# Will this change to a Trainium2 kernel pass its check?

The kernel runs 3 model parts in a row (persimmon, moonl, qwen317) on the 8 cores of one Trainium2 chip. It is written with Tile and Bass and kept as a source tree under src/, which a build step joins into one file. The check builds it, runs it in the instruction-level simulator with the race detector on, and compares the outputs with a reference. The source before the change passes.

## The change

~~~diff
--- a/src/common/attend.py
+++ b/src/common/attend.py
@@ -115,8 +115,12 @@
         for k in range(2):
             last = pe.matmul(bank.f32, slot.t[:, 128 * k : 128 * k + 128], view.out_weights(k, cut), start=k == 0, stop=k == 1)
         slot.free = self.read = job.P.tick(last)
-        hold(job.act, slot.free)
-        bank.free = job.A.tick(job.act.activation(out[:, cut], bank.f32, Act.Copy))
+        if banks is self.late_banks and n % 2:
+            hold(job.dve, slot.free)
+            bank.free = job.V.tick(job.dve.tensor_copy(out[:, cut], bank.f32))
+        else:
+            hold(job.act, slot.free)
+            bank.free = job.A.tick(job.act.activation(out[:, cut], bank.f32, Act.Copy))
         self.copies.append(bank.free)
         if n == view.chunks - 1:
             copies, self.copies = self.copies, []
--- a/src/common/norms.py
+++ b/src/common/norms.py
@@ -20,4 +20,13 @@
     hold(dve, last)
     last = V.tick(dve.bn_aggr(room[:, 24:26], room[:, : 6 * len(parts)]))
     return room[:, 24:25], room[:, 26:27], inverse_root(job, room[:, 26:27], room[:, 25:26], 1.0, eps, last)
+def layer_stats_on_act(job, x, n, eps, room, junk, arrived):
+    act, A = job.act, job.A
+    hold(act, *arrived)
+    last = A.tick(act.activation(junk, x, Act.Identity, accum_out=room[:, 0:1]))
+    hold(act, last)
+    last = A.tick(act.mul(room[:, 1:2], room[:, 0:1], -1.0 / n))
+    hold(act, last)
+    last = A.tick(act.activation(junk, x, Act.Square, bias=room[:, 1:2], accum_out=room[:, 2:3]))
+    return room[:, 1:2], room[:, 3:4], inverse_root(job, room[:, 3:4], room[:, 2:3], 1.0 / n, eps, last)
 
--- a/src/moonl/plan.py
+++ b/src/moonl/plan.py
@@ -45,7 +45,7 @@
     put("angles2", (128, 2, 5, 32), BF16, 211104, (1, 7))
     put("odd_flag", (128, 1), F32, 211744, (0, 8))
     put("qrT", (128, 5, 128), BF16, 122880, (7, 8))
-    put("wide_angles", (128, 5, 128), BF16, 176896, (7, 7))
+    put("wide_angles", (128, 2, 5, 128), BF16, 176896, (5, 7))
     put("latp", (128, 3, 5, 128), BF16, 173056, (7, 7))
     put("qt", (128, 384), F32, 135424, (7, 7))
     put("qx", (128, 384), F32, 136960, (7, 7))
--- a/src/moonl/project.py
+++ b/src/moonl/project.py
@@ -3,21 +3,23 @@
 from src.common.tables import swap
 from src.moonl.config import BLOCKS, HALVES, HEADS, LATENT_BLOCKS, PLAIN, SCALE, TILES
 Op, Act = mybir.AluOpType, mybir.ActivationFunctionType
+def widen_angles(job):
+    m, pool = job.mem, job.pool
+    job.touch(m.angles2, m.wide_angles)
+    hold(pool, *job.angle2_marks)
+    for j in range(2):
+        for part in range(4):
+            dst = m.wide_angles[:, j, :, 32 * part : 32 * part + 32]
+            sign = -1.0 if j == 1 and part % 2 == 0 else 1.0
+            job.widened = job.G.tick(pool.tensor_scalar(dst, m.angles2[:, j], sign, None, Op.mult))
 def turn_tables(job, bank, after):
-    m, pool, pe, act = job.mem, job.pool, job.pe, job.act
-    job.touch(m.turn2_0, m.turn2_1, m.angles2, m.wide_angles, m.table16, bank.pair)
-    hold(pool, *job.angle2_marks, *after)
+    m, pe, act = job.mem, job.pe, job.act
+    job.touch(m.turn2_0, m.turn2_1, m.wide_angles, m.table16, bank.pair)
     for j, table in enumerate((m.turn2_0, m.turn2_1)):
-        for part in range(4):
-            dst = m.wide_angles[:, :, 32 * part : 32 * part + 32]
-            sign = -1.0 if j == 1 and part % 2 == 0 else 1.0
-            widened = job.G.tick(pool.tensor_scalar(dst, m.angles2[:, j], sign, None, Op.mult))
-        hold(pe, widened, bank.free)
+        hold(pe, job.widened, bank.free)
         for t in range(TILES):
-            last = pe.transpose(bank.b16[:, 128 * t : 128 * t + 128], m.wide_angles[:, t, :], job.ident)
-        flipped = job.P.tick(last)
-        hold(pool, flipped)
-        hold(act, flipped)
+            last = pe.transpose(bank.b16[:, 128 * t : 128 * t + 128], m.wide_angles[:, j, t, :], job.ident)
+        hold(act, job.P.tick(last), *after)
         src = bank.b16[:, : 128 * TILES].rearrange("p (t i) -> p t i", t=TILES)
         bank.free = job.turn2_ready = job.A.tick(act.activation(table[:], src, Act.Copy, scale=SCALE))
 class Projection:
@@ -70,18 +72,22 @@
         self.turned = V.tick(dve.tensor_tensor(flat(m.qrT), m.qt[:, :width], m.qx[:, :width], Op.add))
         self.note("qr", half, self.turned)
         return full
-    def keys_values(self, half):
-        job, m, pe, dve, act = self.job, self.job.mem, self.job.pe, self.job.dve, self.job.act
-        latent, tiles = getattr(m, f"latent{half}"), HALVES[half]
-        part, width = slice(tiles[0], tiles[-1] + 1), 128 * len(tiles)
-        job.touch(m.wlift, m.knT, m.krT, m.v2, m.latp)
+    def arrange(self, half):
+        job, m, dve, tiles = self.job, self.job.mem, self.job.dve, HALVES[half]
+        latent, part = getattr(m, f"latent{half}"), slice(tiles[0], tiles[-1] + 1)
+        job.touch(m.krT, m.latp)
         by_tile = lambda ap: ap.rearrange("p t (r i) -> p r t i", r=8)
         for k in range(LATENT_BLOCKS + 1):
             dst = m.latp[:, k, part, :] if k < LATENT_BLOCKS else m.krT[:, part, :]
             moved = dve.tensor_copy(by_tile(dst), latent[:, :, k, :].rearrange("p r (t i) -> p r t i", i=16))
-        moved = job.V.tick(moved)
-        self.note("kr", half, moved)
-        hold(pe, job.wlift_mark, moved)
+        self.moved = job.V.tick(moved)
+        self.note("kr", half, self.moved)
+        job.result([latent], [self.moved])
+    def keys_values(self, half):
+        job, m, pe, dve, act, tiles = self.job, self.job.mem, self.job.pe, self.job.dve, self.job.act, HALVES[half]
+        part, width = slice(tiles[0], tiles[-1] + 1), 128 * len(tiles)
+        job.touch(m.wlift, m.knT, m.v2, m.latp)
+        hold(pe, job.wlift_mark, self.moved)
         source = lambda k: m.latp[:, k, part, :].rearrange("p t c -> p (t c)")
         for h in range(HEADS):
             bank, full = self.columns(half, lambda k: m.wlift[:, k, 256 * h : 256 * h + PLAIN], LATENT_BLOCKS, source)
@@ -99,5 +105,5 @@
             full = job.P.tick(last)
             hold(dve, full)
             bank.free = self.marks["v"][t] = job.V.tick(dve.tensor_copy(m.v2[:, t, :], bank.f32[:, :256]))
-        return full, moved
+        return full
 
--- a/src/persimmon/norm_in.py
+++ b/src/persimmon/norm_in.py
@@ -1,18 +1,24 @@
 from concourse import mybir
-from src.common.norms import layer_stats
+from src.common.norms import layer_stats, layer_stats_on_act
 from src.common.order import hold
-from src.persimmon.config import BLOCKS, EPS
+from src.persimmon.config import BLOCKS, EPS, WIDTH
 Op, Act = mybir.AluOpType, mybir.ActivationFunctionType
 def columns(job):
     m = job.mem
     job.touch(m.norm_cols16, m.norm_cols)
     hold(job.dve, *job.norm_cols_marks)
     job.norm_cols_ready = job.V.tick(job.dve.tensor_copy(m.norm_cols[:], m.norm_cols16[:]))
-def norm_tile(job, t):
+def norm_tile(job, t, on_act=False):
     m, dve = job.mem, job.dve
+    x = m.x[:, t, :]
+    if on_act:
+        job.touch(m.room4, m.norm_junk)
+        less, scale, ready = layer_stats_on_act(job, x, WIDTH, EPS, m.room4, m.norm_junk[:], [job.x_marks[t], job.room4_read])
+        hold(dve, ready)
+        job.room4_read = normed = job.V.tick(dve.tensor_scalar(x, x, less, scale, Op.add, Op.mult))
+        return normed
     job.touch(m.room)
     hold(dve, job.x_marks[t])
-    x = m.x[:, t, :]
     mean, scale, ready = layer_stats(job, [x[:, 512 * i : 512 * i + 512] for i in range(4)], EPS, m.room)
     hold(dve, ready)
     return job.V.tick(dve.tensor_scalar(x, x, mean, scale, Op.subtract, Op.mult))
--- a/src/persimmon/opening.py
+++ b/src/persimmon/opening.py
@@ -6,6 +6,7 @@
 from src.persimmon.rotate import tables as turn_tables
 GROUPS = {0: ((0,), 2), 1: ((1, 2), 2), 3: ((3, 4, 5), 4)}
 NORMS = {0: (1, 2), 1: (3,), 2: (4, 5)}
+ON_ACT = (2, 4)
 class Opening:
     def __init__(self, job, vectors):
         m = self.mem = job.mem
@@ -21,6 +22,7 @@
         self.own = [plan.load_own_rows(job, half, ()) for half in range(2)]
         self.flip_banks, job.v_marks, job.qkT_marks = m.ring(4, 5, 6, 7), [None] * 6, [None] * 6
         self.rotation, self.sets, self.full = Rotation(job), {}, {}
+        job.room4_read = None
     def banks(self, t):
         return self.mem.banks[2 * (t % 2)], self.mem.banks[2 * (t % 2) + 1]
     def begin(self, t):
@@ -41,13 +43,13 @@
             self.full[t] = project(job, t, flipped[t], *self.banks(t))
             if t == 0:
                 for later in NORMS[0]:
-                    normed[later] = norm_in.norm_tile(job, later)
+                    normed[later] = norm_in.norm_tile(job, later, later in ON_ACT)
                 spread_rows(job, self.rows.landed(), (m.banks[2], m.banks[3]))
                 turn_tables(job)
                 continue
             self.begin(t - 1)
             for later in NORMS.get(t, ()):
-                normed[later] = norm_in.norm_tile(job, later)
+                normed[later] = norm_in.norm_tile(job, later, later in ON_ACT)
             self.finish(t - 1)
             if t >= 2:
                 self.flip(t - 2)
--- a/src/persimmon/plan.py
+++ b/src/persimmon/plan.py
@@ -38,6 +38,8 @@
     put("norm_cols16", (128, 2, 16), BF16, 179968, (0, 0))
     put("norm_cols", (128, 2, 16), F32, 180032, (0, 0))
     put("qkv_bias", (128, 768), BF16, 190720, (0, 0))
+    put("norm_junk", (128, 2048), BF16, 173056, (0, 0))
+    put("room4", (128, 4), F32, 177152, (0, 0))
     put("table32", (128, 560), F32, 181248, (0, 0))
     put("vec_rows", (128, 128), BF16, 183488, (0, 0))
     put("res0", (48, 2048), F32, 156672, (1, 5))
@@ -65,13 +67,13 @@
     tile = lambda t: load(m.x[:, t, :], x[128 * t : 128 * t + 128, :])
     job.x_marks = [tile(0)]
     cols = [load(m.norm_cols16[:, j, :], ins[f"persimmon_{n}"].rearrange("(p k) -> p k", k=16)) for j, n in enumerate(("g_a", "b_a"))]
-    job.x_marks += [tile(1), tile(2)]
-    job.norm_cols_marks, job.wqkv_marks = cols, [[] for _ in range(4)]
-    for part in range(4):
+    job.norm_cols_marks, job.wqkv_marks = cols, [[], []]
+    for part in range(2):
         for j, n in enumerate("qkv"):
             w = ins[f"persimmon_w_{n}"].rearrange("(p k) c -> p k c", k=16)
-            ks = slice(4 * part, 4 * part + 4)
+            ks = slice(8 * part, 8 * part + 8)
             job.wqkv_marks[part].append(load(m.wqkv[:, j, ks, :], w[:, ks, :]))
+        job.x_marks.append(tile(part + 1))
     job.x_marks += [tile(t) for t in range(3, 6)]
 def load_rows(job, batch):
     m, ins, at = job.mem, job.ins, 0
--- a/src/persimmon/qkv.py
+++ b/src/persimmon/qkv.py
@@ -6,8 +6,8 @@
     hold(pe, qk_bank.free, v_bank.free)
     for k in range(BLOCKS):
         hold(pe, flipped[k])
-        if k % 4 == 0:
-            hold(pe, *job.wqkv_marks[k // 4])
+        if k % 8 == 0:
+            hold(pe, *job.wqkv_marks[k // 8])
         rows, first, last = m.hT[:, k, 128 * t : 128 * t + 128], k == 0, k == BLOCKS - 1
         pe.matmul(qk_bank.f32, rows, m.wqkv[:, 0:2, k, :], start=first, stop=last)
         end = pe.matmul(v_bank.f32[:, :256], rows, m.wqkv[:, 2, k, :], start=first, stop=last)
--- a/src/schedule.py
+++ b/src/schedule.py
@@ -40,10 +40,10 @@
         own, steps = persimmon_opening(job)
     with x.block([*(r[:] for r in received), m.gathered0[:], m.gathered1[:]], sends=8):
         for t in range(6):
-            with job.section():
-                if t == 5:
+            if t == 4:
+                with job.section():
+                    advance(steps, 1)
                     p_middle.flip_half(job, 0, normed, (m.banks[0], m.banks[1]))
-            if t == 5:
                 x.gather(m.gathered0[:], m.flipped0[:])
             with job.section():
                 if t == 3:
@@ -55,13 +55,13 @@
         assert next(steps, None) is None
         up = p_mlp.Up(job)
         with job.section():
-            up.blocks(0, range(0, 2))
+            up.blocks(0, range(0, 1))
             normed = p_middle.norm_rows(job, 1, own[1], m.ring(6, 7))
-            up.blocks(0, range(2, 5))
+            up.blocks(0, range(1, 4))
             p_middle.flip_half(job, 1, normed, (m.banks[4], m.banks[5]))
         x.gather(m.gathered1[:], m.flipped1[:])
         with job.section():
-            up.blocks(0, range(5, 8))
+            up.blocks(0, range(4, 8))
         with job.section():
             raised = up.blocks(1, range(8))
             m_plan.load_gate_up(job, [raised])
@@ -85,6 +85,8 @@
         for t in range(6):
             rows = sender(job)(t)
             with job.section():
+                if t == 3:
+                    m_project.widen_angles(job)
                 if t == 4:
                     normed = enter_moonl(job, 0)
                 copies, lowered = p_mlp.down(job, t, rows, banks, (job.up_ready, *job.wdn_marks))
@@ -104,9 +106,10 @@
         x.gather(m.latent0[:], lat[:])
         with job.section():
             job.result([m.tokens0], [projection.queries(0)])
+            projection.arrange(0)
             normed = enter_moonl(job, 1)
         with job.section():
-            job.result([m.latent0], projection.keys_values(0))
+            projection.keys_values(0)
             own, flipped = m_enter.flip(job, 1, m.entry_normed, normed, "moonl_g_a", flips)
         x.gather(m.tokens1[:], own[:])
         attention = m_attention.begin(job, projection.marks)
@@ -119,9 +122,9 @@
         with job.section():
             advance(steps, 2)
             projection.banks, projection.swap_banks = m.ring(0, 1, 7), m.ring(4)
-            read = projection.queries(1)
-            full, moved = projection.keys_values(1)
-            job.result([m.tokens1, m.latent1], [read, full, moved])
+            job.result([m.tokens1], [projection.queries(1)])
+            projection.arrange(1)
+            full = projection.keys_values(1)
             q_plan.load_weights(job, [full])
             q_plan.load_small(job, [full])
             q_prepare.tables(job)
~~~

## Review

The diff moves flip_half and the first gather in src/schedule.py, splits keys_values into arrange and keys_values, and moves widen_angles into a down section. This look asks in which order sections, gathers and blocks stand around those hunks, and what each section holds before the change.

~~~text
$ cat -n src/schedule.py | sed -n '28,107p'
28	    m = job.mem
29	    opening = p_opening.Opening(job, p_plan.VECTORS + m_plan.VECTORS + q_plan.VECTORS)
30	    projected = opening.projections()
31	    m_plan.load_projections(job, [projected])
32	    steps = p_attention.begin(job).tiles(range(6), sender(job))
33	    advance(steps, 3)
34	    opening.close(m.banks[7])
35	    return opening.own, steps
36	def persimmon_attention_up(job):
37	    m, x = job.mem, job.exchange
38	    received = numbered(m, "recv", range(6))
39	    with job.section():
40	        own, steps = persimmon_opening(job)
41	    with x.block([*(r[:] for r in received), m.gathered0[:], m.gathered1[:]], sends=8):
42	        for t in range(6):
43	            with job.section():
44	                if t == 5:
45	                    p_middle.flip_half(job, 0, normed, (m.banks[0], m.banks[1]))
46	            if t == 5:
47	                x.gather(m.gathered0[:], m.flipped0[:])
48	            with job.section():
49	                if t == 3:
50	                    advance(steps, 3)
51	                    normed = p_middle.norm_rows(job, 0, own[0], m.ring(0, 1, 7))
52	                _, rows, copies = finish(steps)
53	                job.result([rows], copies)
54	            x.scatter(received[t][:], rows[:])
55	        assert next(steps, None) is None
56	        up = p_mlp.Up(job)
57	        with job.section():
58	            up.blocks(0, range(0, 2))
59	            normed = p_middle.norm_rows(job, 1, own[1], m.ring(6, 7))
60	            up.blocks(0, range(2, 5))
61	            p_middle.flip_half(job, 1, normed, (m.banks[4], m.banks[5]))
62	        x.gather(m.gathered1[:], m.flipped1[:])
63	        with job.section():
64	            up.blocks(0, range(5, 8))
65	        with job.section():
66	            raised = up.blocks(1, range(8))
67	            m_plan.load_gate_up(job, [raised])
68	            m_plan.load_attention(job, [raised])
69	            m_attention.silence_copy(job)
70	    job.up_ready = up.ready
71	def own_rows(job, half):
72	    return getattr(job.mem, f"rows{half}")[: m_config.rows(half), : m_config.WIDTH]
73	def enter_moonl(job, half):
74	    m = job.mem
75	    job.tail_marks[half] = p_tail.rows_out(job, half, m.ring(6, 7))[-1:]
76	    return m_enter.norm(job, half, own_rows(job, half), job.tail_marks[half], m.entry_normed)
77	def persimmon_down_moonl_entry(job):
78	    m, x = job.mem, job.exchange
79	    received = numbered(m, "recv", range(6))
80	    gathers = [m.tokens0, m.tokens1, m.latent0, m.latent1]
81	    job.tail_marks, job.normed2_read, job.latn_read = [None, None], None, None
82	    flips = (m.banks[4], m.banks[5])
83	    with x.block([*(r[:] for r in received), *(g[:] for g in gathers)], sends=10):
84	        banks = m.ring(0, 1, 2, 3)
85	        for t in range(6):
86	            rows = sender(job)(t)
87	            with job.section():
88	                if t == 4:
89	                    normed = enter_moonl(job, 0)
90	                copies, lowered = p_mlp.down(job, t, rows, banks, (job.up_ready, *job.wdn_marks))
91	                job.result([rows], copies)
92	            x.scatter(received[t][:], rows[:])
93	            if t == 4:
94	                with job.section():
95	                    own, flipped = m_enter.flip(job, 0, m.entry_normed, normed, "moonl_g_a", flips)
96	                x.gather(m.tokens0[:], own[:])
97	        projection = m_project.Projection(job)
98	        with job.section():
99	            ready = m_enter.latent(job, 0, own, flipped, m.banks[6])
100	            m_plan.load_down(job, [lowered])
101	            q_plan.load_keys(job, [lowered])
102	            m_project.turn_tables(job, m.banks[4], [lowered])
103	            lat = m_enter.flip_latent(job, 0, ready, m.banks[7])
104	        x.gather(m.latent0[:], lat[:])
105	        with job.section():
106	            job.result([m.tokens0], [projection.queries(0)])
107	            normed = enter_moonl(job, 1)
~~~

Lines 28 to 107 showed the order: at t == 3 the section advances steps by 3 and norms half 0, and at t == 5 half 0 is flipped and gathered. The rest of src/schedule.py was not shown. This look, following the name advance in the diff, asks where advance and finish come from and what sender(job) hands out, since the change adds one advance at t == 4.

~~~text
$ cat -n src/schedule.py | sed -n '1,27p'
1	from src.common.arena import BF16
2	from src.common.attend import advance, finish
3	from src.moonl import attention as m_attention
4	from src.moonl import config as m_config
5	from src.moonl import enter as m_enter
6	from src.moonl import middle as m_middle
7	from src.moonl import mlp as m_mlp
8	from src.moonl import plan as m_plan
9	from src.moonl import project as m_project
10	from src.moonl import tail as m_tail
11	from src.persimmon import attention as p_attention
12	from src.persimmon import middle as p_middle
13	from src.persimmon import mlp as p_mlp
14	from src.persimmon import opening as p_opening
15	from src.persimmon import plan as p_plan
16	from src.persimmon import tail as p_tail
17	from src.qwen317 import attend as q_attend
18	from src.qwen317 import enter as q_enter
19	from src.qwen317 import finish as q_finish
20	from src.qwen317 import plan as q_plan
21	from src.qwen317 import prepare as q_prepare
22	from src.qwen317 import project as q_project
23	def numbered(m, name, numbers):
24	    return [getattr(m, f"{name}{i}") for i in numbers]
25	def sender(job):
26	    return lambda tile: getattr(job.mem, f"send{tile % 3}")
27	def persimmon_opening(job):
~~~

Lines 1 to 27 gave the answer: sender names send0 to send2 by tile modulo 3, and advance and finish are imported from src/common/attend.py. This look opens that file at the diff's first hunk. It asks which engine frees slots and banks.

~~~text
$ cat -n src/common/attend.py | sed -n '53,132p'
53	        job, pe = self.job, self.job.pe
54	        u.banks = self.score_banks.next()
55	        u.pair = u.banks[0].pair
56	        job.touch(u.pair, job.mem.table16, *self.view.operands[0])
57	        hold(pe, u.banks[0].free, u.banks[1].free, *self.view.score_marks(u.tile))
58	        for start in range(0, u.keys, 512):
59	            stop = min(start + 512, u.keys)
60	            terms = self.view.score_terms(u.head, u.tile, slice(start, stop))
61	            for j, (q, k) in enumerate(terms):
62	                ends = stop < u.keys and j == len(terms) - 1
63	                pe.matmul(u.pair[:, start:stop], q, k, start=j == 0, stop=ends)
64	        u.scored = job.P.tick(pe.matmul(u.pair[:, u.keys - 128 : u.keys], job.ident, job.causal, start=False, stop=True))
65	    def soften(self, u):
66	        job = self.job
67	        u.probs, room = self.probs.next(), self.rooms.next()
68	        top, u.total = room[:, 0:1], room[:, 1:2]
69	        job.touch(u.pair, self.room, u.probs.t)
70	        u.p, s = u.probs.t[:, : u.keys], u.pair[:, : u.keys]
71	        hold(job.dve, u.scored)
72	        maxed = job.V.tick(job.dve.tensor_reduce(top, s, AX.X, Op.max, negate=True))
73	        hold(job.act, maxed, u.probs.free)
74	        u.exped = job.A.tick(job.act.activation(u.p, s, Act.Exp, bias=top, accum_out=u.total))
75	        u.banks[0].free = u.banks[1].free = u.exped
76	    def flip(self, u):
77	        job, dve, pe = self.job, self.job.dve, self.job.pe
78	        hold(dve, u.exped)
79	        inverted = job.V.tick(dve.reciprocal(u.total, u.total))
80	        hold(dve, inverted)
81	        ready = job.V.tick(dve.tensor_scalar(u.p, u.p, u.total, None, Op.mult))
82	        u.bank = self.flip_banks.next()
83	        job.touch(u.bank.pair, self.room, u.probs.t, job.mem.table16)
84	        hold(pe, ready, u.bank.free)
85	        for k in range(u.tile + 1):
86	            cut = slice(128 * k, 128 * k + 128)
87	            last = pe.transpose(u.bank.b16[:, cut], u.p[:, cut], job.ident)
88	        u.probs.free = u.turned = job.P.tick(last)
89	    def mix(self, u):
90	        job, pe, view = self.job, self.job.pe, self.view
91	        u.flips = self.flips.next()
92	        job.touch(u.flips.t, self.mix_bank.pair, u.bank.pair, *view.operands[1])
93	        hold(job.dve, u.turned, u.flips.free)
94	        u.bank.free = job.V.tick(job.dve.tensor_copy(u.flips.t[:, : u.keys], u.bank.b16[:, : u.keys]))
95	        hold(pe, u.bank.free, *view.value_marks(u.tile))
96	        if u.head == 0:
97	            hold(pe, self.mix_bank.free)
98	        rows, cols = view.mix_place(u.head)
99	        for k in range(u.tile + 1):
100	            flipped = u.flips.t[:, 128 * k : 128 * k + 128]
101	            last = pe.matmul(self.mix_bank.f32[rows, cols], view.values(u.head, k), flipped, start=k == 0, stop=k == u.tile)
102	        u.flips.free = u.mixed = job.P.tick(last)
103	    def collect(self, u, out):
104	        job, slot = self.job, self.mixes.next()
105	        job.touch(slot.t, self.mix_bank.pair)
106	        hold(job.act, u.mixed, slot.free)
107	        self.mix_bank.free = job.A.tick(job.act.activation(slot.t[:], self.mix_bank.f32[:, :256], Act.Copy))
108	        self.chunks = [(u.tile, slot, self.mix_bank.free, out, n) for n in range(self.view.chunks)]
109	    def output(self, banks):
110	        job, pe, view = self.job, self.job.pe, self.view
111	        tile, slot, mixed, out, n = self.chunks.pop(0)
112	        bank, cut = banks.next(), slice(512 * n, 512 * n + 512)
113	        job.touch(bank.pair, slot.t, out, *view.operands[2])
114	        hold(pe, mixed, bank.free, *view.out_marks)
115	        for k in range(2):
116	            last = pe.matmul(bank.f32, slot.t[:, 128 * k : 128 * k + 128], view.out_weights(k, cut), start=k == 0, stop=k == 1)
117	        slot.free = self.read = job.P.tick(last)
118	        hold(job.act, slot.free)
119	        bank.free = job.A.tick(job.act.activation(out[:, cut], bank.f32, Act.Copy))
120	        self.copies.append(bank.free)
121	        if n == view.chunks - 1:
122	            copies, self.copies = self.copies, []
123	            return tile, out, copies
~~~

Lines 53 to 123 showed that output frees its bank through an ACT copy at line 119 and appends that mark to copies at line 120; they did not show where late_banks is set, nor how advance steps. Hazards so far: copies of mixed engine marks, and an advance count that could emit outputs early. This look asks where late_banks is chosen and what each step emits.

~~~text
$ cat -n src/common/attend.py | sed -n '1,52p'
1	from concourse import mybir
2	from src.common.arena import BF16, F32
3	from src.common.order import Ring, Slot, hold
4	Op, Act = mybir.AluOpType, mybir.ActivationFunctionType
5	AX = mybir.AxisListType
6	def place(mem, prefix, at, phases):
7	    for i in range(2):
8	        mem.place(f"{prefix}probs{i}", (128, 768), BF16, at + 1536 * i, phases)
9	        mem.place(f"{prefix}probsT{i}", (128, 768), BF16, at + 3072 + 1536 * i, phases)
10	        mem.place(f"{prefix}mixT{i}", (128, 256), BF16, at + 6144 + 512 * i, phases)
11	    mem.place(f"{prefix}soft_room", (128, 8), F32, at + 7168, phases)
12	def advance(steps, n):
13	    for _ in range(n):
14	        assert next(steps) is None
15	def finish(steps):
16	    while (done := next(steps)) is None:
17	        pass
18	    return done
19	class Unit:
20	    def __init__(self, tile, head):
21	        self.tile, self.head, self.keys = tile, head, 128 * (tile + 1)
22	class Attention:
23	    def __init__(self, job, view):
24	        m = job.mem
25	        self.job, self.view = job, view
26	        self.score_banks = Ring([m.banks[0:2], m.banks[2:4]])
27	        self.flip_banks, self.mix_bank = m.ring(4, 5), m.banks[6]
28	        self.out_banks, self.late_banks = m.ring(7), m.ring(7, 0, 1, 2, 3)
29	        pair = lambda name: Ring([Slot(getattr(m, f"{view.prefix}{name}{i}")) for i in range(2)])
30	        self.probs, self.flips, self.mixes = pair("probs"), pair("probsT"), pair("mixT")
31	        self.room = getattr(m, f"{view.prefix}soft_room")
32	        self.rooms = Ring([self.room[:, 2 * i : 2 * i + 2] for i in range(4)])
33	        self.chunks, self.copies = [], []
34	    def tiles(self, tiles, send):
35	        units = [Unit(t, h) for t in tiles for h in range(self.view.heads)]
36	        n = len(units)
37	        for i in range(-2, n + 1):
38	            if i + 2 < n:
39	                self.scores(units[i + 2])
40	            if 0 <= i + 1 < n:
41	                self.soften(units[i + 1])
42	            if 0 <= i < n:
43	                self.flip(units[i])
44	            if i >= 1:
45	                self.mix(units[i - 1])
46	            done = [self.output(self.out_banks) for _ in range(min(self.view.chunks_a_step, len(self.chunks)))]
47	            if i >= 1 and units[i - 1].head == self.view.heads - 1:
48	                self.collect(units[i - 1], send(units[i - 1].tile))
49	            yield done[-1] if done else None
50	        while self.chunks:
51	            yield self.output(self.late_banks)
52	    def scores(self, u):
~~~

This look follows the calls job.touch, job.result, job.section and tick in the diff and asks where src/ defines them, together with hold and the ring of banks, because the mixed marks of copies and of self.moved, job.widened and job.room4_read hang on these definitions.

~~~text
$ grep -rnE 'def (touch|result|section|tick|hold|block|scatter|gather|ring|landed|rows_out|flip_half|begin|silence_copy)\b|late_banks|recv|angle2_marks|wide_angles|flipped0|room4|krT|odd_flag' src
src/moonl/tail.py:4:def rows_out(job, half, banks):
src/moonl/tail.py:7:    received = [getattr(m, f"recv{t}")[:, :WIDTH] for t in HALVES[half]]
src/moonl/tail.py:10:    job.result([out, *(getattr(m, f"recv{t}") for t in HALVES[half])], [*marks, read])
src/moonl/project.py:8:    job.touch(m.turn2_0, m.turn2_1, m.angles2, m.wide_angles, m.table16, bank.pair)
src/moonl/project.py:9:    hold(pool, *job.angle2_marks, *after)
src/moonl/project.py:12:            dst = m.wide_angles[:, :, 32 * part : 32 * part + 32]
src/moonl/project.py:17:            last = pe.transpose(bank.b16[:, 128 * t : 128 * t + 128], m.wide_angles[:, t, :], job.ident)
src/moonl/project.py:77:        job.touch(m.wlift, m.knT, m.krT, m.v2, m.latp)
src/moonl/project.py:80:            dst = m.latp[:, k, part, :] if k < LATENT_BLOCKS else m.krT[:, part, :]
src/moonl/plan.py:22:    put("krT", (128, 5, 128), BF16, 23040, (7, 8))
src/moonl/plan.py:46:    put("odd_flag", (128, 1), F32, 211744, (0, 8))
src/moonl/plan.py:48:    put("wide_angles", (128, 5, 128), BF16, 176896, (7, 7))
src/moonl/plan.py:58:    job.touch(m.wq2, m.wkv, m.wlift, m.angles2, m.own_angles, m.odd_flag)
src/moonl/plan.py:68:    job.angle2_marks = []
src/moonl/plan.py:71:        job.angle2_marks.append(load(m.angles2[:, j], src.rearrange("(t p) c -> p t c", p=128)))
src/moonl/plan.py:75:            job.angle2_marks.append(load(m.own_angles[at : at + 16, half, j, :], own))
src/moonl/plan.py:76:    flags = job.nc.inline_tensor(np.repeat(np.array([[1.0], [0.0]], np.float32), 128, axis=1), name="odd_flags")
src/moonl/plan.py:77:    job.flag_mark = load(m.odd_flag[:], flags[bass.ds(odd, 1), :].rearrange("o p -> p o"))
src/moonl/enter.py:35:    hold(dve, scaled, *job.angle2_marks)
src/moonl/attention.py:10:        self.operands = [m.qnT, m.knT, m.qrT, m.krT], [m.v2], [m.wo2]
src/moonl/attention.py:19:        return [plain, (m.qrT[part, tile, :], flat(m.krT[part])[:, keys])]
src/moonl/attention.py:28:def silence_copy(job):
src/moonl/attention.py:30:    job.touch(m.wo2, m.odd_flag)
src/moonl/attention.py:33:    job.wo2_ready = job.G.tick(job.pool.tensor_scalar(rows, rows, m.odd_flag[:], None, mybir.AluOpType.mult))
src/moonl/attention.py:34:def begin(job, marks):
src/moonl/middle.py:8:    received = [getattr(m, f"recv{t}") for t in HALVES[half]]
src/schedule.py:38:    received = numbered(m, "recv", range(6))
src/schedule.py:47:                x.gather(m.gathered0[:], m.flipped0[:])
src/schedule.py:79:    received = numbered(m, "recv", range(6))
src/schedule.py:131:    received = numbered(m, "recv", range(5))
src/schedule.py:170:    received = numbered(m, "recv", range(6))
src/schedule.py:194:    with x.block([m.recv0[:]], sends=1):
src/schedule.py:197:            read = q_enter.tokens(job, m.recv5, banks, flip_bank)
src/schedule.py:198:            job.result([m.recv5], [read])
src/schedule.py:205:        x.stack_rows(m.recv0[:], m.y3[:])
src/schedule.py:207:            q_finish.total(job, m.recv0, banks)
src/common/arena.py:32:    def ring(self, *numbers):
src/common/stream.py:20:    def landed(self):
src/common/order.py:8:    def tick(self, inst):
src/common/order.py:12:def hold(engine, *marks):
(57 lines in all)
~~~

Line 51 of src/common/attend.py alone uses late_banks, after the last unit; lines 37 to 49 fix the steps. The grep put wide_angles at 176896 for phase 7; it did not show where section, touch or result are defined. Hazard: the widened tile now spans phases 5 to 7. This look asks who else lies there and where angle2_marks are loaded.

~~~text
$ cat -n src/moonl/plan.py | sed -n '10,89p'
10	    "moonl_w_gate": (None, EIGHT),
11	    "moonl_w_up": (None, EIGHT),
12	    "moonl_w_down": (EIGHT, None),
13	}
14	VECTORS = [f"moonl_{n}" for n in ("g_a", "g_c", "g_m")]
15	def place(mem):
16	    put = mem.place
17	    put("tokens0", (128, 8, 12, 48), BF16, 0, (5, 9))
18	    put("tokens1", (128, 8, 12, 32), BF16, 9216, (5, 9))
19	    put("latent0", (128, 8, 4, 48), BF16, 15360, (5, 7))
20	    put("latent1", (128, 8, 4, 32), BF16, 18432, (5, 7))
21	    put("v2", (128, 5, 256), BF16, 20480, (7, 8))
22	    put("krT", (128, 5, 128), BF16, 23040, (7, 8))
23	    put("wq2", (128, 12, 384), BF16, 49152, (1, 7))
24	    put("wkv", (128, 12, 448), BF16, 58368, (1, 7))
25	    put("wlift", (128, 3, 512), BF16, 69120, (1, 7))
26	    put("wgu", (128, 12, 1024), BF16, 73728, (5, 9))
27	    put("wo2", (128, 2, 1536), BF16, 98304, (5, 8))
28	    put("wdn2", (128, 4, 1536), BF16, 139264, (7, 10))
29	    put("qnT", (128, 2, 5, 128), BF16, 151552, (7, 8))
30	    put("knT", (128, 2, 5, 128), BF16, 154112, (7, 8))
31	    put("hid2T", (128, 4, 5, 128), BF16, 151552, (9, 10))
32	    put("res20", (48, 1536), F32, 156672, (8, 11))
33	    put("res21", (32, 1536), F32, 164864, (8, 11))
34	    attend.place(mem, "m_", 173056, (8, 8))
35	    put("own0", (128, 12, 48), BF16, 193536, (5, 10))
36	    put("ownlat0", (128, 4, 48), BF16, 194688, (5, 10))
37	    put("own1", (128, 12, 32), BF16, 195072, (5, 10))
38	    put("ownlat1", (128, 4, 32), BF16, 195840, (5, 10))
39	    put("entry_normed", (48, 1536), BF16, 156672, (6, 7))
40	    put("middle_normed", (48, 1536), BF16, 130048, (8, 10))
41	    put("lat32", (48, 128), F32, 104448, (5, 7))
42	    put("latn", (48, 512), BF16, 104960, (5, 7))
43	    put("room3", (128, 8), F32, 210816, (5, 11))
44	    put("own_angles", (48, 2, 2, 32), BF16, 210848, (1, 7))
45	    put("angles2", (128, 2, 5, 32), BF16, 211104, (1, 7))
46	    put("odd_flag", (128, 1), F32, 211744, (0, 8))
47	    put("qrT", (128, 5, 128), BF16, 122880, (7, 8))
48	    put("wide_angles", (128, 5, 128), BF16, 176896, (7, 7))
49	    put("latp", (128, 3, 5, 128), BF16, 173056, (7, 7))
50	    put("qt", (128, 384), F32, 135424, (7, 7))
51	    put("qx", (128, 384), F32, 136960, (7, 7))
52	    put("qraw", (128, 384), BF16, 138496, (7, 7))
53	    for i in range(2):
54	        put(f"turn2_{i}", (128, 5, 128), F32, 124160 + 2560 * i, (7, 7))
55	        put(f"silu{i}", (128, 384), F32, 134144 + 1536 * i, (9, 9))
56	def load_projections(job, after):
57	    m, ins, load = job.mem, job.ins, job.stream.load
58	    job.touch(m.wq2, m.wkv, m.wlift, m.angles2, m.own_angles, m.odd_flag)
59	    odd = job.rank % 2
60	    by_block = lambda name: ins[f"moonl_{name}"].rearrange("(k p) c -> p k c", p=128)
61	    job.wkv_mark = load(m.wkv[:], by_block("w_kv"), after)
62	    job.wq2_marks = []
63	    for h in range(2):
64	        for first, width, at in ((0, 128, 128 * h), (128, 64, 256 + 64 * h)):
65	            src = by_block("w_q")[:, :, bass.ds(odd * 192 + (192 * h + first), width)]
66	            job.wq2_marks.append(load(m.wq2[:, :, at : at + width], src, after))
67	    job.wlift_mark = load(m.wlift[:], by_block("w_lift")[:, :, bass.ds(odd * 256, 512)], after)
68	    job.angle2_marks = []
69	    for j, n in enumerate(("cos", "sin")):
70	        src = ins[f"moonl_{n}"]
71	        job.angle2_marks.append(load(m.angles2[:, j], src.rearrange("(t p) c -> p t c", p=128)))
72	        for t in range(5):
73	            half, at = t // 3, 16 * (t % 3)
74	            own = src[bass.ds(job.rank * 16 + 128 * t, 16), :]
75	            job.angle2_marks.append(load(m.own_angles[at : at + 16, half, j, :], own))
76	    flags = job.nc.inline_tensor(np.repeat(np.array([[1.0], [0.0]], np.float32), 128, axis=1), name="odd_flags")
77	    job.flag_mark = load(m.odd_flag[:], flags[bass.ds(odd, 1), :].rearrange("o p -> p o"))
78	def load_attention(job, after):
79	    m, odd = job.mem, job.rank % 2
80	    job.touch(m.wo2)
81	    wo = job.ins["moonl_w_o"][bass.ds(odd * 128, 256), :].rearrange("(k p) c -> p k c", p=128)
82	    job.wo2_mark = job.stream.load(m.wo2[:], wo, after)
83	def load_gate_up(job, after):
84	    m, load = job.mem, job.stream.load
85	    job.touch(m.wgu)
86	    job.wgu_marks = []
87	    for j, n in enumerate(("gate", "up")):
88	        w = job.ins[f"moonl_w_{n}"].rearrange("(k p) c -> p k c", p=128)
89	        for i in range(2):
~~~

The diff places norm_junk at 173056 and room4 at 177152 in phase 0 and reorders the x loads, as the hunks on src/persimmon/plan.py show. This look asks which other tiles of this file occupy those bytes in phase 0, which occupy 176896 to 179456 in phases 5 to 7, and where flipped0 and the send tiles lie.

~~~text
$ cat -n src/persimmon/plan.py | sed -n '8,87p'
8	    **{f"persimmon_w_{n}": (EIGHT, None) for n in ("o", "down")},
9	}
10	VECTORS = [f"persimmon_{n}" for n in ("g_m", "b_m", "b_up")]
11	def place(mem):
12	    put = mem.place
13	    put("x", (128, 6, 2048), BF16, 0, (0, 0))
14	    put("gathered0", (128, 8, 16, 48), BF16, 0, (1, 4))
15	    put("gathered1", (128, 8, 16, 48), BF16, 12288, (1, 4))
16	    put("hT", (128, 16, 768), BF16, 24576, (0, 0))
17	    for i in range(6):
18	        put(f"recv{i}", (128, 2048), BF16, 24576 + 4096 * i, (1, 11))
19	    put("wqkv", (128, 3, 16, 256), BF16, 49152, (0, 0))
20	    put("wup", (128, 16, 1024), BF16, 73728, (0, 4))
21	    put("wdn", (128, 8, 2048), BF16, 106496, (0, 6))
22	    put("wo", (128, 2, 2048), BF16, 139264, (0, 2))
23	    put("qkT", (128, 4, 768), BF16, 147456, (0, 2))
24	    put("v", (128, 6, 256), BF16, 153600, (0, 2))
25	    put("hidT", (128, 8, 6, 128), BF16, 139264, (3, 6))
26	    for i in range(2):
27	        put(f"qk{i}", (128, 8, 64), F32, 156672 + 2048 * i, (0, 0))
28	        put(f"turned{i}", (128, 8, 64), F32, 160768 + 2048 * i, (0, 0))
29	        put(f"squares{i}", (128, 8, 64), F32, 164864 + 2048 * i, (0, 0))
30	        put(f"crossed{i}", (128, 8, 32), F32, 168960 + 1024 * i, (0, 0))
31	        put(f"qkr{i}", (128, 512), BF16, 171008 + 1024 * i, (0, 0))
32	        put(f"qk_sums{i}", (128, 16), F32, 192256 + 64 * i, (0, 0))
33	    put("turn_a", (128, 6, 2, 64), F32, 186112, (0, 0))
34	    put("turn_b", (128, 6, 2, 32), F32, 189184, (0, 0))
35	    put("angles", (128, 2, 6, 16), BF16, 177792, (0, 0))
36	    put("head_gain", (128, 2, 64), F32, 183744, (0, 0))
37	    put("small_rows", (1, 896), BF16, 184256, (0, 0))
38	    put("norm_cols16", (128, 2, 16), BF16, 179968, (0, 0))
39	    put("norm_cols", (128, 2, 16), F32, 180032, (0, 0))
40	    put("qkv_bias", (128, 768), BF16, 190720, (0, 0))
41	    put("table32", (128, 560), F32, 181248, (0, 0))
42	    put("vec_rows", (128, 128), BF16, 183488, (0, 0))
43	    put("res0", (48, 2048), F32, 156672, (1, 5))
44	    put("res1", (48, 2048), F32, 164864, (1, 7))
45	    for i in range(2):
46	        put(f"relu{i}", (128, 384), F32, 151552 + 1536 * i, (3, 4))
47	    attend.place(mem, "p_", 173056, (1, 2))
48	    for i in range(3):
49	        put(f"send{i}", (128, 2048), BF16, 181248 + 4096 * i, (1, 11))
50	    put("flipped0", (128, 16, 48), BF16, 193536, (1, 4))
51	    put("flipped1", (128, 16, 48), BF16, 195072, (1, 4))
52	    put("rows0", (48, 2048), BF16, 196608, (1, 11))
53	    put("rows1", (48, 2048), BF16, 200704, (1, 11))
54	    put("table16", (128, 560), BF16, 204800, (0, 11))
55	    put("vec_cols", (128, 128), F32, 205920, (0, 11))
56	    put("bias_rows", (33, 2048), BF16, 206432, (0, 7))
57	    put("ones", (33, 128), BF16, 211776, (0, 7))
58	    put("room", (128, 32), F32, 210528, (0, 11))
59	    put("room2", (128, 32), F32, 210656, (0, 11))
60	    put("eps", (128, 2), F32, 210784, (0, 11))
61	def load_inputs(job):
62	    m, ins, load = job.mem, job.ins, job.stream.load
63	    job.touch(m.wqkv, m.angles, m.norm_cols16)
64	    x = ins["persimmon_x"]
65	    tile = lambda t: load(m.x[:, t, :], x[128 * t : 128 * t + 128, :])
66	    job.x_marks = [tile(0)]
67	    cols = [load(m.norm_cols16[:, j, :], ins[f"persimmon_{n}"].rearrange("(p k) -> p k", k=16)) for j, n in enumerate(("g_a", "b_a"))]
68	    job.x_marks += [tile(1), tile(2)]
69	    job.norm_cols_marks, job.wqkv_marks = cols, [[] for _ in range(4)]
70	    for part in range(4):
71	        for j, n in enumerate("qkv"):
72	            w = ins[f"persimmon_w_{n}"].rearrange("(p k) c -> p k c", k=16)
73	            ks = slice(4 * part, 4 * part + 4)
74	            job.wqkv_marks[part].append(load(m.wqkv[:, j, ks, :], w[:, ks, :]))
75	    job.x_marks += [tile(t) for t in range(3, 6)]
76	def load_rows(job, batch):
77	    m, ins, at = job.mem, job.ins, 0
78	    job.touch(m.small_rows, m.angles)
79	    for n in ("b_q", "b_k", "b_v", "g_qn", "g_kn"):
80	        src = ins[f"persimmon_{n}"].rearrange("(o c) -> o c", o=1)
81	        batch.load(m.small_rows[:, at : at + src.shape[1]], src)
82	        at += src.shape[1]
83	    for j, n in enumerate(("cos", "sin")):
84	        batch.load(m.angles[:, j], ins[f"persimmon_{n}"].rearrange("(t p) c -> p t c", p=128))
85	def load_weights(job):
86	    m, ins, load = job.mem, job.ins, job.stream.load
87	    job.touch(m.wo, m.wup, m.wdn)
~~~

Answer on bytes: in these two files nothing in phases 5 to 7 besides latp ends or begins inside 176896 to 179456, and phase 0 shows no tile on norm_junk or room4. Still open: Qwen tiles, and marks across sections. This look asks where section, touch and result are defined, what chunks_a_step holds, and which Qwen tiles begin near these addresses.

~~~text
$ grep -rnE 'def (touch|result|section)\b|chunks_a_step|chunks =|heads =|, 17[0-9]{4}, \(|, 18[0-9]{4}, \(|flip_half|class (Stream|Exchange|Job|Arena)|score_marks|^HEADS|, HEADS' src
src/moonl/config.py:2:HEADS, PLAIN, TURNED, VALUE = 2, 128, 64, 128
src/moonl/project.py:4:from src.moonl.config import BLOCKS, HALVES, HEADS, LATENT_BLOCKS, PLAIN, SCALE, TILES
src/moonl/plan.py:34:    attend.place(mem, "m_", 173056, (8, 8))
src/moonl/plan.py:48:    put("wide_angles", (128, 5, 128), BF16, 176896, (7, 7))
src/moonl/plan.py:49:    put("latp", (128, 3, 5, 128), BF16, 173056, (7, 7))
src/moonl/attention.py:6:    prefix, heads, chunks, chunks_a_step = "m_", HEADS, 3, 2
src/moonl/attention.py:12:    def score_marks(self, tile):
src/schedule.py:45:                    p_middle.flip_half(job, 0, normed, (m.banks[0], m.banks[1]))
src/schedule.py:61:            p_middle.flip_half(job, 1, normed, (m.banks[4], m.banks[5]))
src/common/arena.py:13:class Arena:
src/common/stream.py:2:class Stream:
src/common/exchange.py:4:class Exchange:
src/common/job.py:6:class Job:
src/common/job.py:19:    def section(self):
src/common/job.py:27:    def touch(self, *tensors):
src/common/job.py:32:    def result(self, tensors, marks):
src/common/attend.py:46:            done = [self.output(self.out_banks) for _ in range(min(self.view.chunks_a_step, len(self.chunks)))]
src/common/attend.py:57:        hold(pe, u.banks[0].free, u.banks[1].free, *self.view.score_marks(u.tile))
src/common/attend.py:108:        self.chunks = [(u.tile, slot, self.mix_bank.free, out, n) for n in range(self.view.chunks)]
src/persimmon/config.py:2:HEADS, HEAD, TURN = 4, 64, 16
src/persimmon/plan.py:33:    put("turn_a", (128, 6, 2, 64), F32, 186112, (0, 0))
src/persimmon/plan.py:34:    put("turn_b", (128, 6, 2, 32), F32, 189184, (0, 0))
src/persimmon/plan.py:35:    put("angles", (128, 2, 6, 16), BF16, 177792, (0, 0))
src/persimmon/plan.py:36:    put("head_gain", (128, 2, 64), F32, 183744, (0, 0))
src/persimmon/plan.py:37:    put("small_rows", (1, 896), BF16, 184256, (0, 0))
src/persimmon/plan.py:38:    put("norm_cols16", (128, 2, 16), BF16, 179968, (0, 0))
src/persimmon/plan.py:39:    put("norm_cols", (128, 2, 16), F32, 180032, (0, 0))
src/persimmon/plan.py:41:    put("table32", (128, 560), F32, 181248, (0, 0))
src/persimmon/plan.py:42:    put("vec_rows", (128, 128), BF16, 183488, (0, 0))
src/persimmon/plan.py:47:    attend.place(mem, "p_", 173056, (1, 2))
src/persimmon/attention.py:2:from src.persimmon.config import HEAD, HEADS
src/persimmon/attention.py:4:    prefix, heads, chunks, chunks_a_step = "p_", HEADS, 4, 1
src/persimmon/attention.py:9:    def score_marks(self, tile):
src/persimmon/middle.py:24:def flip_half(job, half, normed, banks):
~~~

The grep showed src/persimmon/attention.py:4 with 4 chunks, 1 per step and HEADS 4, so tile 4 starts output on the step after tile 3 ends, inside the new first section; it listed no Qwen tile, but its pattern misses other forms. This look asks what section, touch and result at src/common/job.py:19-32 require of a send tile written in two sections.

~~~text
$ cat -n src/common/job.py | sed -n '1,60p'
1	from contextlib import contextmanager
2	from src.common.arena import Arena
3	from src.common.exchange import Exchange
4	from src.common.order import Clock, hold
5	from src.common.stream import Stream
6	class Job:
7	    def __init__(self, tc, ins, outs):
8	        self.tc, self.nc, self.ins, self.outs = tc, tc.nc, ins, outs
9	        nc = tc.nc
10	        self.pe, self.dve, self.act, self.pool, self.sp = nc.tensor, nc.vector, nc.scalar, nc.gpsimd, nc.sync
11	        self.P, self.V, self.A, self.G = (Clock(tc, f"{n}_count") for n in ("pe", "dve", "act", "pool"))
12	        self.mem = Arena(nc)
13	        self.early, self.late = tc.alloc_semaphore("section_open"), tc.alloc_semaphore("section_result")
14	        self.stream = Stream(self, depth=12)
15	        self.exchange = Exchange(self)
16	        self.rank = self.sp.partition_id()
17	        self.done, self.results = None, []
18	    @contextmanager
19	    def section(self):
20	        self.done, self.results = {(self.early, 1): [], (self.late, 1): []}, []
21	        with self.tc.tile_critical(done=self.done):
22	            self.pe.nop().then_inc(self.early, 1)
23	            yield
24	            hold(self.pool, *self.results)
25	            self.pool.nop().then_inc(self.late, 1)
26	        self.done = None
27	    def touch(self, *tensors):
28	        listed = self.done[self.early, 1]
29	        for t in tensors:
30	            if all(t.name != x.name for x in listed):
31	                listed.append(t[:])
32	    def result(self, tensors, marks):
33	        self.done[self.late, 1] += [t[:] for t in tensors]
34	        self.results += marks
~~~

The diff moves wide_angles to phases 5 to 7 and adds norm_junk and room4 in phase 0, and the grep placed Arena at src/common/arena.py:13. This look asks whether phases are checked against one another at placement, since that decides whether the new placements can be refused.

~~~text
$ cat -n src/common/arena.py | sed -n '1,75p'
1	from concourse import mybir
2	from src.common.order import Ring
3	F32, BF16 = mybir.dt.float32, mybir.dt.bfloat16
4	SIZE = {F32: 4, BF16: 2}
5	BASE = 16512
6	BYTES = 212736
7	class Bank:
8	    def __init__(self, pair, half):
9	        self.pair = pair
10	        self.f32 = pair[:, 512 * half : 512 * half + 512]
11	        self.b16 = self.f32.bitcast(BF16)
12	        self.free = None
13	class Arena:
14	    def __init__(self, nc):
15	        self.nc, self.placed, self.mem = nc, [], {}
16	        self.slab = nc.alloc_sbuf_tensor("slab", [128, BYTES], mybir.dt.uint8)
17	        self.pairs = [nc.alloc_psum_tensor(f"pair{i}", [128, 1024], F32) for i in range(4)]
18	        self.banks = [Bank(self.pairs[i // 2], i % 2) for i in range(8)]
19	    def place(self, name, shape, dtype, at, phases):
20	        size = SIZE[dtype]
21	        for n in shape[1:]:
22	            size *= n
23	        assert at % 32 == 0 and at + size <= BYTES, (name, at, size)
24	        for other, lo, hi, first, last in self.placed:
25	            apart = at >= hi or lo >= at + size or phases[0] > last or first > phases[1]
26	            assert apart, f"{name} at {at}+{size} meets {other} at {lo}..{hi}"
27	        self.placed.append((name, at, at + size, *phases))
28	        self.mem[name] = self.nc.alloc_sbuf_tensor_at(name, list(shape), dtype, offset=BASE + at)
29	        return self.mem[name]
30	    def __getattr__(self, name):
31	        return self.__dict__["mem"][name]
32	    def ring(self, *numbers):
33	        return Ring(self.banks[i] for i in numbers)
~~~

src/common/job.py:20-34 gave it: a section opens with a PE nop and ends with a pool nop after its result marks. src/common/arena.py:24-26 asserts against overlap whenever phases meet. Still open: Qwen tiles written with sums, readers of copies after the mixed ACT and DVE marks, inverse_root, act.mul, other wqkv_marks readers, and exchange order. This look asks about the first five.

~~~text
$ grep -rnE '17[3-9][0-9]{3}( \+|,|\))|act\.mul\(|wqkv_marks|copies|def inverse_root|inverse_root\(|turn_tables\(|keys_values|widened|latp' src
src/qwen317/project.py:25:    scaled = inverse_root(job, m.stats3[:, 4:6], m.stats3[:, 2:4], 1.0 / HEAD, EPS, squared)
src/qwen317/enter.py:11:    copies = []
src/qwen317/enter.py:19:        copies.append(bank.free)
src/qwen317/enter.py:22:            copies.append(bank.free)
src/qwen317/enter.py:23:    hold(act, *copies)
src/qwen317/enter.py:25:    scaled = inverse_root(job, m.stats3[:n, 1:2], m.stats3[:n, 0:1], 1.0 / WIDTH, EPS, squared)
src/qwen317/finish.py:10:    copies, _ = partial_sums(job, banks, rows, GROUP, weights, WIDTH, out, (mixed, job.wo3_mark), SEQUENCES)
src/qwen317/finish.py:11:    job.result([m.y3], copies)
src/moonl/project.py:6:def turn_tables(job, bank, after):
src/moonl/project.py:14:            widened = job.G.tick(pool.tensor_scalar(dst, m.angles2[:, j], sign, None, Op.mult))
src/moonl/project.py:15:        hold(pe, widened, bank.free)
src/moonl/project.py:73:    def keys_values(self, half):
src/moonl/project.py:77:        job.touch(m.wlift, m.knT, m.krT, m.v2, m.latp)
src/moonl/project.py:80:            dst = m.latp[:, k, part, :] if k < LATENT_BLOCKS else m.krT[:, part, :]
src/moonl/project.py:85:        source = lambda k: m.latp[:, k, part, :].rearrange("p t c -> p (t c)")
src/moonl/project.py:98:                last = pe.matmul(bank.f32[:, :256], m.latp[:, k, t, :], values[:, k, :, PLAIN:], start=k == 0, stop=k == LATENT_BLOCKS - 1)
src/moonl/plan.py:34:    attend.place(mem, "m_", 173056, (8, 8))
src/moonl/plan.py:48:    put("wide_angles", (128, 5, 128), BF16, 176896, (7, 7))
src/moonl/plan.py:49:    put("latp", (128, 3, 5, 128), BF16, 173056, (7, 7))
src/moonl/enter.py:14:    scaled = inverse_root(job, room[:n, 1:2], room[:n, 0:1], 1.0 / WIDTH, EPS, squared)
src/moonl/enter.py:34:    scaled = inverse_root(job, room[:n, 3:4], room[:n, 2:3], 1.0 / LATENT, EPS, squared)
src/schedule.py:52:                _, rows, copies = finish(steps)
src/schedule.py:53:                job.result([rows], copies)
src/schedule.py:90:                copies, lowered = p_mlp.down(job, t, rows, banks, (job.up_ready, *job.wdn_marks))
src/schedule.py:91:                job.result([rows], copies)
src/schedule.py:102:            m_project.turn_tables(job, m.banks[4], [lowered])
src/schedule.py:109:            job.result([m.latent0], projection.keys_values(0))
src/schedule.py:123:            full, moved = projection.keys_values(1)
src/schedule.py:138:                _, rows, copies = finish(steps)
src/schedule.py:139:                job.result([rows], copies)
src/schedule.py:179:                copies, _ = m_mlp.down(job, t, rows, banks, gate_up.ready)
src/schedule.py:180:                job.result([rows], copies)
src/common/attend.py:33:        self.chunks, self.copies = [], []
src/common/attend.py:120:        self.copies.append(bank.free)
src/common/attend.py:122:            copies, self.copies = self.copies, []
src/common/attend.py:123:            return tile, out, copies
src/common/norms.py:9:def inverse_root(job, out, src, scale, eps, ready):
src/common/norms.py:22:    return room[:, 24:25], room[:, 26:27], inverse_root(job, room[:, 26:27], room[:, 25:26], 1.0, eps, last)
src/persimmon/opening.py:46:                turn_tables(job)
src/persimmon/plan.py:35:    put("angles", (128, 2, 6, 16), BF16, 177792, (0, 0))
(46 lines in all)
~~~

The 40 lines shown of 46 list copies consumed at lines 53 and 139 through job.result, which takes every mark; they show no act.mul use, no wqkv_marks line and not the body of inverse_root, so those three stay open. This look asks what exchange counts per send decide, because the gather of flipped0 now precedes scatter 4.

~~~text
$ cat -n src/common/exchange.py | sed -n '1,78p'
1	from contextlib import contextmanager
2	CORES = 8
3	ALL = [list(range(CORES))]
4	class Exchange:
5	    def __init__(self, job):
6	        self.job, self.call, self.used = job, None, 0
7	    @contextmanager
8	    def block(self, buffers, sends):
9	        with self.job.tc.collective(replica_groups=ALL, sems=sends, shared_outs=buffers) as self.call:
10	            self.used = 0
11	            yield
12	    def send(self, dst, src, **pattern):
13	        sem = self.call.sems[self.used]
14	        self.used += 1
15	        count = self.call.remote_dma_broadcast_einops(dst, src, remote_sem=sem, **pattern)
16	        self.call.wait_inc(sem, count, acquire=[dst])
17	    def scatter(self, dst, src):
18	        self.send(dst, src, rearrange="R (S i) n -> S (R i) n")
19	    def gather(self, dst, src):
20	        self.send(dst, src, repeat="R p k i -> S p R k i")
21	    def gather_rows(self, dst, src):
22	        self.send(dst, src, repeat="R p n -> S R p n")
23	    def stack_rows(self, dst, src):
24	        self.send(dst, src, repeat="R p n -> S (R p) n")
~~~

src/common/exchange.py:12-16 answered: each send takes the next semaphore of its block and its own count, so moving the gather of flipped0 ahead of scatter 4 swaps the semaphores of these two sends. Unread and open are the bodies of inverse_root, Stream, flip_half, Up.blocks and part of keys_values. Does the check on the changed kernel find a fault in any of these or in the closed hazards?

## Verdict

1. The change puts odd late outputs on DVE, takes the norm statistics of two tiles on ACT, widens angles at t == 3, arranges the latent of half 0 a section earlier and moves the first gather.
2. Late outputs: PE waits for bank.free (attend.py:114). Both callers pass all copies to job.result (schedule.py:53, 139), and pool waits for them (job.py:24), so mixed marks are safe.
3. Placement: norm_junk is 173056 + 4096 = 177152; room4 ends at 177168, before angles at 177792; qkr1 ends at 173056. wide_angles is 176896 + 2560 = 179456; latp ends at 176896. The attention tiles there have phases (1, 2) and (8, 8). Printed lines show no overlap.
4. Early gather: tile 3 ends at step 20. Step 21 softens unit 22, freeing banks 0 and 1; unit 23 holds banks 2 and 3. The first chunk of tile 4 is in copies before the scatter. Each send has its own semaphore (exchange.py:13-16).
5. turn_tables: PE waits for job.widened, ACT for the transposes and lowered. Pool's result waits of earlier sections precede the widening.
6. arrange: latent is listed as a result with self.moved, and PE waits for self.moved.
7. The weightiest risk is overlap with attention scratch: exp waits for PE scores (attend.py:71-74), and it likely comes out ordered. Open: inverse_root, act.mul, Stream with fewer loads, other wqkv_marks readers, flip_half, Up.blocks, the rest of keys_values; a fault there is judged unlikely.

Forecast: passes.

## The check

~~~text
tile_stack_persimmon_moonl_qwen317.py: 38 modules, 1781 lines
Relative error of output 0 in the simulator: 3.855e-03
Relative error of output 1 in the simulator: 5.332e-03
Relative error of output 2 in the simulator: 5.106e-03
1 passed
~~~

## What the pass rests on

The check passed with relative errors up to 5.332e-03. By src/common/attend.py:37-41 the new advance(steps, 1) at t == 4 lets unit 22 leave banks 0 and 1 before flip_half takes them. This look at the flip_half that grep placed at src/persimmon/middle.py:24 asks what it does with its two banks.

~~~text
$ cat -n src/persimmon/middle.py | sed -n '1,45p'
1	from concourse import mybir
2	from src.common.flip import flip_rows
3	from src.common.fold import fold
4	from src.common.norms import layer_stats
5	from src.common.order import hold
6	from src.persimmon.config import BLOCKS, EPS, WIDTH
7	Op = mybir.AluOpType
8	ROWS = 48
9	def norm_rows(job, half, own, banks):
10	    m, dve = job.mem, job.dve
11	    rows, res = getattr(m, f"rows{half}"), getattr(m, f"res{half}")
12	    received = [getattr(m, f"recv{3 * half + j}") for j in range(3)]
13	    job.touch(res, rows, m.room2, m.ones, m.bias_rows)
14	    hold(job.pe, job.bias_row_marks[0], job.ones_ready)
15	    hold(dve, *own)
16	    bias = m.ones[0:1, :], m.bias_rows[0:1, :]
17	    marks, read = fold(job, received, ROWS, WIDTH, banks, rows, res, bias)
18	    hold(dve, *marks)
19	    parts = [res[:, 512 * i : 512 * i + 512] for i in range(4)]
20	    mean, scale, ready = layer_stats(job, parts, EPS, m.room2[:ROWS, :])
21	    hold(dve, ready)
22	    job.result(received, [read])
23	    return job.V.tick(dve.tensor_scalar(rows[:], res[:], mean, scale, Op.subtract, Op.mult))
24	def flip_half(job, half, normed, banks):
25	    m = job.mem
26	    rows, out = getattr(m, f"rows{half}"), getattr(m, f"flipped{half}")
27	    job.touch(rows)
28	    marks, _ = flip_rows(job, rows, ROWS, BLOCKS, banks, out, "persimmon_g_m", "persimmon_b_m", (normed,))
29	    job.result([out], marks)
~~~

Line 28 shows that flip_half hands its banks to flip_rows. This look follows that name in src/common and asks how a bank is taken, held and freed there, and which engine copies it out.

~~~text
$ grep -rnE 'def .*flip|transpose\(|bank\.free|banks\[|\.next\(\)' src/common
src/common/flip.py:5:def flip_rows(job, src, rows, blocks, banks, out, gain, bias=None, wait=()):
src/common/flip.py:12:        hold(pe, bank.free)
src/common/flip.py:14:            last = pe.transpose(bank.b16[:, rows * at : rows * at + rows], src[:, 128 * k : 128 * k + 128], job.ident[:rows, :rows])
src/common/flip.py:26:        bank.free = (job.V if which else job.A).tick(last)
src/common/flip.py:27:        marks.append(bank.free)
src/common/products.py:8:        bank, cut = banks.next(), slice(512 * n, 512 * n + 512)
src/common/products.py:10:        hold(pe, bank.free)
src/common/products.py:16:            bank.free = job.V.tick(job.dve.tensor_copy(out[:, cut], bank.f32[:tokens, :]))
src/common/products.py:19:            bank.free = job.A.tick(job.act.activation(out[:, cut], bank.f32[:tokens, :], Act.Copy))
src/common/products.py:20:        marks.append(bank.free)
src/common/arena.py:33:        return Ring(self.banks[i] for i in numbers)
src/common/tables.py:42:    hold(job.pe, job.tables_ready, job.vec_landed, bank.free)
src/common/tables.py:43:    flipped = job.P.tick(job.pe.transpose(bank.b16[:, :n], m.vec_rows[:n, :], job.ident[:n, :n]))
src/common/tables.py:45:    bank.free = job.cols_ready = job.V.tick(job.dve.tensor_copy(m.vec_cols[:, :n], bank.b16[:, :n]))
src/common/fold.py:9:        bank, cut = banks.next(), slice(512 * n, 512 * n + 512)
src/common/fold.py:11:        hold(pe, bank.free)
src/common/fold.py:19:        bank.free = job.V.tick(dve.tensor_tensor(out[:, cut], bank.f32[:rows, :], base[:, cut], Op.add))
src/common/fold.py:20:        marks.append(bank.free)
src/common/attend.py:26:        self.score_banks = Ring([m.banks[0:2], m.banks[2:4]])
src/common/attend.py:27:        self.flip_banks, self.mix_bank = m.ring(4, 5), m.banks[6]
src/common/attend.py:54:        u.banks = self.score_banks.next()
src/common/attend.py:55:        u.pair = u.banks[0].pair
src/common/attend.py:57:        hold(pe, u.banks[0].free, u.banks[1].free, *self.view.score_marks(u.tile))
src/common/attend.py:67:        u.probs, room = self.probs.next(), self.rooms.next()
src/common/attend.py:75:        u.banks[0].free = u.banks[1].free = u.exped
src/common/attend.py:76:    def flip(self, u):
src/common/attend.py:82:        u.bank = self.flip_banks.next()
src/common/attend.py:84:        hold(pe, ready, u.bank.free)
src/common/attend.py:87:            last = pe.transpose(u.bank.b16[:, cut], u.p[:, cut], job.ident)
src/common/attend.py:91:        u.flips = self.flips.next()
src/common/attend.py:94:        u.bank.free = job.V.tick(job.dve.tensor_copy(u.flips.t[:, : u.keys], u.bank.b16[:, : u.keys]))
src/common/attend.py:95:        hold(pe, u.bank.free, *view.value_marks(u.tile))
src/common/attend.py:97:            hold(pe, self.mix_bank.free)
src/common/attend.py:104:        job, slot = self.job, self.mixes.next()
src/common/attend.py:107:        self.mix_bank.free = job.A.tick(job.act.activation(slot.t[:], self.mix_bank.f32[:, :256], Act.Copy))
src/common/attend.py:108:        self.chunks = [(u.tile, slot, self.mix_bank.free, out, n) for n in range(self.view.chunks)]
src/common/attend.py:112:        bank, cut = banks.next(), slice(512 * n, 512 * n + 512)
src/common/attend.py:114:        hold(pe, mixed, bank.free, *view.out_marks)
src/common/attend.py:120:            bank.free = job.V.tick(job.dve.tensor_copy(out[:, cut], bank.f32))
src/common/attend.py:123:            bank.free = job.A.tick(job.act.activation(out[:, cut], bank.f32, Act.Copy))
(41 lines in all)
~~~

flip_rows frees alternate banks on DVE and ACT at src/common/flip.py:26 and waits for bank.free at line 12; losing the extra step could skew one head's scores. The arrival wait that arrange takes through job.result looks heavier. This look asks where lib/concourse/tile.py defines wait_inc and acquire.

~~~text
$ grep -rnE 'def (wait_inc|tile_critical|collective)|acquire|def remote_dma_broadcast_einops' lib/concourse/tile.py
(library or docs, not printed)
~~~

The grep pointed to wait_inc in lib/concourse/tile.py at line 727. This look at lines 727 to 786 asks which other instructions wait for the arrivals, so that a section that no longer lists latent0 is judged on what still orders it.

~~~text
$ cat -n lib/concourse/tile.py | sed -n '727,786p'
(library or docs, not printed)
~~~

Lines 739 to 742 of wait_inc say that what this core later reads or writes in a buffer given as acquire= waits for the arrivals; the docstring lists further cases. In src/common/job.py:32-34 the result listing is how a section names latent0. Does the kernel still pass when arrange keeps its moved mark but no longer lists latent?

The listing of latent in the result of arrange names latent0 and latent1 to Tile for the section that reads them. x.gather announces their arrival through wait_inc with acquire=[dst], and that listing makes the section wait for the peers. For half 0 the change moved the DVE copies a section earlier, and the listing moved with them. Without it the section can still wait for the token gathers, but nothing read orders the DVE copies after the latent arrivals, so they should race with remote writes or meet older bytes left there by gathered1.

~~~diff
--- a/src/moonl/project.py
+++ b/src/moonl/project.py
@@ -82,7 +82,7 @@
             moved = dve.tensor_copy(by_tile(dst), latent[:, :, k, :].rearrange("p r (t i) -> p r t i", i=16))
         self.moved = job.V.tick(moved)
         self.note("kr", half, self.moved)
-        job.result([latent], [self.moved])
+        job.result([], [self.moved])
     def keys_values(self, half):
         job, m, pe, dve, act, tiles = self.job, self.job.mem, self.job.pe, self.job.dve, self.job.act, HALVES[half]
         part, width = slice(tiles[0], tiles[-1] + 1), 128 * len(tiles)
~~~

The check should fail on the DVE copies out of latent0 or latent1: likely a bad read of bytes last written through another tensor, otherwise a RaceCondition against the remote writes of the latent gather.

~~~text
tile_stack_persimmon_moonl_qwen317.py: 38 modules, 1781 lines
Relative error of output 0 in the simulator: 3.855e-03
Relative error of output 1 in the simulator: 5.332e-03
Relative error of output 2 in the simulator: 5.106e-03
1 passed
~~~

The kernel passed without the listing, so that listing is not what the pass rests on. The split also turned the local mark moved into self.moved, which crosses from arrange to keys_values. Does the kernel fail when PE no longer waits for self.moved, above all in half 1, where both run in one section?

The wait for self.moved on PE guards the handover from arrange, whose DVE copies write latp, to keys_values, whose PE products read it. For half 1 both run in one section, so no section boundary stands between the copies and the products, and the remaining wait for wlift_mark concerns only a weight. Without self.moved PE should read half 1 of latp before DVE has written it, and find bytes that earlier attention scratch left at those addresses.

~~~diff
--- a/src/moonl/project.py
+++ b/src/moonl/project.py
@@ -87,7 +87,7 @@
         job, m, pe, dve, act, tiles = self.job, self.job.mem, self.job.pe, self.job.dve, self.job.act, HALVES[half]
         part, width = slice(tiles[0], tiles[-1] + 1), 128 * len(tiles)
         job.touch(m.wlift, m.knT, m.v2, m.latp)
-        hold(pe, job.wlift_mark, self.moved)
+        hold(pe, job.wlift_mark)
         source = lambda k: m.latp[:, k, part, :].rearrange("p t c -> p (t c)")
         for h in range(HEADS):
             bank, full = self.columns(half, lambda k: m.wlift[:, k, 256 * h : 256 * h + PLAIN], LATENT_BLOCKS, source)
~~~

The check should fail in keys_values on a PE product reading latp: likely a bad read of bytes last written through an attention scratch tile, otherwise a RaceCondition between the DVE copies and the PE reads.

~~~text
tile_stack_persimmon_moonl_qwen317.py: 38 modules, 1781 lines
E   concourse.bass_interp.WorkerFailure: Worker process crashed during simulation: 1 (exit code 1), 3 (exit code 1), 4 (exit code 1), 6 (exit code 1)
E   Worker 1 raised RuntimeError: Attempt to read data for sbuf tensor timed_kernel/latp_200 (id: 111) accessed memory that's potentially conflicting with
E     - timed_kernel/p_probs0_141 (debug: Some(OpDebugInfo(OpDebugInfoData { op_name: None, tensorizer_id: None, filename: Some("tile_stack_persimmon_moonl_qwen317.py"), lineno: Some(56), bass_funcname: Some("common_arena__Arena.place"), kernel_name: Some("test_tile_stack_persimmon_moonl_qwen317:timed_kernel"), 
E    [len(self.mem_ids) = 143]
E   caused by RuntimeError: in instruction I-4013: OpDebugInfo(OpDebugInfoData { op_name: None, tensorizer_id: None, filename: Some("tile_stack_persimmon_moonl_qwen317.py"), lineno: Some(724), bass_funcname: Some("moonl_project__Projection.columns"), kernel_name: Some("test_tile_stack_persimmon_moonl_qwen317:timed_kernel"), 
E   (The other workers' errors are in this exception's `raised`, and on stderr.)
1 failed
~~~

## Why

In src/moonl/project.py arrange has DVE copy the latents into latp, and keys_values has PE wait for self.moved before its products read latp. When the second try took that wait out, the check failed: worker 1, core 0, stopped at a read of latp in Projection.columns, reported as potentially conflicting with p_probs0. The message names no half, and the runs do not isolate the change's other edits.

The first try slipped in taking the latent entry in job.result for what makes the section wait for the peers; the pass did not need that entry: without it, and with self.moved still given to job.result, the check passed with the same three relative errors.

In these runs, dropping PE's wait for the DVE copies into latp failed, while keeping it held, with or without latent listed as a result.

Read before the verdict: src/schedule.py:28-107, src/schedule.py:1-27, src/common/attend.py:53-132, src/common/attend.py:1-52, src/moonl/plan.py:10-89, src/persimmon/plan.py:8-87, src/common/job.py:1-60, src/common/arena.py:1-75, src/common/exchange.py:1-78.
